# Will this change to a Trainium2 kernel pass its check?

The kernel runs 3 model parts in a row (ditxl, bertb, codegen350) on the 8 cores of one Trainium2 chip. It is written with Tile and Bass and kept as a source tree under src/, which a build step joins into one file. The check builds it, runs it in the instruction-level simulator with the race detector on, and compares the outputs with a reference. The source before the change passes.

## The change

~~~diff
--- a/src/codegen350/ff.py
+++ b/src/codegen350/ff.py
@@ -1,13 +1,13 @@
 from src.common import exchange
 from src.common.kernel import ACT
 from src.codegen350 import config as c
-from src.codegen350.load import COUNTS
+from src.common.stream import landed
 HID, SHARE, SUM = 3, (4, 5), 6
 def up(k, first, last_chunk):
     t, s, pe = k.t, k.s, k.pe
     ps = k.bank(HID)[:, : 4 * c.B].rearrange("p (m b) -> p m b", m=4)
     if first == 0:
-        pe.wait_ge(s.late_u, COUNTS["late_u"])
+        landed(k, pe, "c_wup")
     for m in range(first, last_chunk):
         for j in range(c.KC):
             last = pe.matmul(ps[:, m, :], t.c_wup[:, j, 128 * m : 128 * m + 128], t.c_hT[:, j, :], start=j == 0, stop=j == c.KC - 1)
--- a/src/codegen350/load.py
+++ b/src/codegen350/load.py
@@ -9,19 +9,16 @@
     return tile[:], src.rearrange("b h (p two) e -> (h p) b (two e)", two=2)
 def keys(k, i):
     issue(k, f"c_k{i}", piece(k, "k_past", i, (k.t.c_k0, k.t.c_k1, k.t.c_k2, k.t.c_k3)[i]))
-COUNTS = {"late_q": 48, "late_u": 32, "late_f": 16 * (2 + 2), "late_v": 64}
-def late(k, sem, dmas):
-    for dst, src in dmas:
-        k.sp.dma_start(dst, src).then_inc(sem, 16)
 def qkv(k):
-    late(k, k.s.late_q, [(k.t.c_wqkv[:, i], k.ins["codegen350_w_" + n].rearrange("(k p) n -> p k n", p=128)) for i, n in enumerate("qkv")])
-def ff(k, i):
-    dst, name = ((k.t.c_wup, "w_up"), (k.t.c_wdn, "w_down"))[i]
-    late(k, (k.s.late_u, k.s.late_f)[i], parts(dst, k.ins["codegen350_" + name].rearrange("(k p) n -> p k n", p=128), dst.shape[1] // 2))
-def values(k, i):
-    late(k, k.s.late_v, [piece(k, "v_past", i, (k.t.c_v0, k.t.c_v1, k.t.c_v2, k.t.c_v3)[i])])
-def out(k):
+    issue(k, "c_wqkv", *[(k.t.c_wqkv[:, i], k.ins["codegen350_w_" + n].rearrange("(k p) n -> p k n", p=128)) for i, n in enumerate("qkv")])
+def up(k, depth):
+    issue(k, "c_wup", *parts(k.t.c_wup, k.ins["codegen350_w_up"].rearrange("(k p) n -> p k n", p=128), 1), depth=depth)
+def down(k, depth):
+    issue(k, "c_wdn", *parts(k.t.c_wdn, k.ins["codegen350_w_down"].rearrange("(k p) n -> p k n", p=128), 1), depth=depth)
+def values(k, i, depth):
+    dst, src = piece(k, "v_past", i, (k.t.c_v0, k.t.c_v1, k.t.c_v2, k.t.c_v3)[i])
+    issue(k, f"c_v{i}", *parts(dst, src, 4), depth=depth)
+def out(k, depth):
     src = k.ins["codegen350_w_o"].rearrange("(h e) n -> e h n", h=2)
-    for i in range(2):
-        late(k, k.s.late_f, [(k.t.c_wo[64 * i : 64 * i + 64], src)])
+    issue(k, "c_wo", *[(k.t.c_wo[64 * i : 64 * i + 64], src) for i in range(2)], depth=depth)
 
--- a/src/codegen350/qkv.py
+++ b/src/codegen350/qkv.py
@@ -2,7 +2,7 @@
 from src.common.kernel import ALU
 from src.common.norm_t import Norm, affine, center, mean_pe, scaled, variance
 from src.codegen350 import config as c
-from src.codegen350.load import COUNTS
+from src.common.stream import landed
 BANKS = {"q": 4, "k": 6, "v": 7, "qr": 0, "kr": 6}
 STATS = (0, 4)
 def hand_over(k):
@@ -31,7 +31,7 @@
     for i, n in enumerate("qkv"):
         ps = k.bank(BANKS[n])[:, : c.B]
         if i == 0:
-            pe.wait_ge(s.late_q, COUNTS["late_q"])
+            landed(k, pe, "c_wqkv")
         for j in range(c.KC):
             if i == 0:
                 pe.wait_ge(s.cl_dve, 5 + j)
--- a/src/common/sems.py
+++ b/src/common/sems.py
@@ -1,6 +1,6 @@
 from src.common.stream import NAMES as STREAM
 COMMON = (
-    "su_pool su_fix enda got0 got1 end end2 late_q late_u late_f late_v sent sent_m1 sent_m2 sent_mix sent_h2 sent_h2b sent_hand sent_bmix sent_hc sent_ff sent_x1 sent_pair sent0 own0 sent1 "
+    "su_pool su_fix enda got0 got1 end end2 sent sent_m1 sent_m2 sent_mix sent_h2 sent_h2b sent_hand sent_bmix sent_hc sent_ff sent_x1 sent_pair sent0 own0 sent1 "
     "own1 sent2 own2 at_pe at_max at_row at_exp at_pv at_mix"
 ).split()
 DITXL = (
--- a/src/common/stream.py
+++ b/src/common/stream.py
@@ -2,12 +2,13 @@
 NAMES = [f"stream{i}" for i in range(RING)]
 def parts(dst, src, n):
     return [(dst[:, a : min(a + n, dst.shape[1])], src[:, a : min(a + n, dst.shape[1])]) for a in range(0, dst.shape[1], n)]
-def issue(k, name, *dmas):
+def issue(k, name, *dmas, depth=RING):
     marks = k.landed[name] = {}
     for dst, src in dmas:
         i = k.issued % RING
-        if k.counts[i]:
-            k.sp.wait_ge(k.ring[i], k.counts[i])
+        for w in {i, (k.issued - depth) % RING}:
+            if k.counts[w]:
+                k.sp.wait_ge(k.ring[w], k.counts[w])
         k.counts[i] += 16
         k.issued += 1
         marks[k.ring[i]] = k.counts[i]
--- a/src/plan.py
+++ b/src/plan.py
@@ -43,8 +43,7 @@
 assert received_end <= EARLY_AT + 2 * 6912 and early_end <= MIDDLE_AT and over_wo_end <= ff_at and over_up_end <= ff_at + 10368
 assert c_acts_end <= k2_at and acts_end <= FIRST_AT, (c_acts_end - k2_at, acts_end - FIRST_AT)
 assert FREE >= 0, FREE
-LOADED = {"late_f": {"c_wdn", "c_wo"}, "late_v": {"c_v0", "c_v1", "c_v2", "c_v3"}}
-LATE = LOADED["late_f"] | LOADED["late_v"]
+LATE = {"c_wdn", "c_wo", "c_v0", "c_v1", "c_v2", "c_v3"}
 NEW = {"c_nmax", "c_mrow", "c_ps", "c_dd", "c_u", "c_mix", "c_part"}
 SUM = {"c_pr", "c_blk", "c_y", "c_xo", "c_bdn", "ones", "ident"}
 FIRST = {n for n, *_ in PLAN} - LATE - NEW - SUM | {"ident", "ones", "c_xo", "c_bdn"}
--- a/src/schedule.py
+++ b/src/schedule.py
@@ -9,8 +9,7 @@
 from src.codegen350 import qkv as cqkv
 from src import stream_order as stream
 from src.codegen350 import load as gload
-from src.codegen350.load import COUNTS
-from src.plan import FIRST, LOADED, SECOND, SUM
+from src.plan import FIRST, LATE, SECOND, SUM
 from src.common import exchange, setup
 from src.common.warm import warm
 from src.ditxl import columns, down, heads, ln1, load, mod, oproj, out, own, qkv, stats, up
@@ -171,10 +170,11 @@
                     nc.sync.dma_start(out, src)
     used = lambda names: [v[:] for n, v in vars(t).items() if n in names]
     first = {(s.enda, 1): used(FIRST) + [k.psum[:]], (s.got0, 1): [k.y0[0][:, :], k.y1[:, :]]}
-    for n, tensors in LOADED.items():
-        first[getattr(s, n), COUNTS[n]] = used(tensors)
     with tc.tile_critical(name="layers", done=first):
         stream.stream(k)
+        for n in sorted(LATE):
+            for mark in k.landed[n].items():
+                first.setdefault(mark, []).extend(used({n}))
         start(k)
         ditxl(k)
         bertb(k)
--- a/src/stream_order.py
+++ b/src/stream_order.py
@@ -1,6 +1,7 @@
 from src.bertb import load as b
 from src.codegen350 import load as g
 from src.common.exchange import SENT
+from src.common.stream import landed
 from src.ditxl import load as d
 def stream(k):
     s, wait = k.s, k.sp.wait_ge
@@ -12,6 +13,9 @@
     g.keys(k, 2), g.keys(k, 3)
     wait(s.sent_mix, 3 * SENT)
     b.up(k, 0), b.up(k, 1)
+    g.up(k, 2)
+    wait(s.op1_pe, 4)
+    g.values(k, 1, 2), g.values(k, 2, 2)
     wait(s.sent_hand, 2 * SENT)
     b.down(k)
     g.keys(k, 0)
@@ -19,11 +23,10 @@
     g.keys(k, 1)
     wait(s.bo_pe, 3)
     g.qkv(k)
-    wait(s.sent_pair, SENT)
-    g.values(k, 1)
+    g.values(k, 3, 2)
+    wait(s.up_pe, 10)
+    g.values(k, 0, 2), g.down(k, 2)
     wait(s.sent_hc, SENT)
-    g.ff(k, 0)
-    g.values(k, 2), g.values(k, 3), g.values(k, 0)
-    g.ff(k, 1), g.out(k)
-    wait(s.late_v, 64)
+    g.out(k, 8)
+    landed(k, k.sp, "c_v0", "c_wdn", "c_wo")
 
~~~

## Review

The diff moves the loads of c_wqkv, c_wup, c_wdn, c_wo and c_v0 to c_v3 from late semaphores to the stream ring; c_v1 and c_v2 now come after a new wait on op1_pe, c_v0 and c_wdn after a new wait on up_pe. The first hunk of src/plan.py names LATE, so this look starts there: at which offsets do these tiles lie, and which other tiles share those bytes?

~~~text
$ cat -n src/plan.py | sed -n '1,60p'
1	from concourse import mybir
2	from src.common.arena import BASE, END, run
3	from src.bertb import plan as b
4	from src.codegen350 import plan as c
5	from src.ditxl import plan as d
6	BF, F32 = mybir.dt.bfloat16, mybir.dt.float32
7	f, z = "load", "cout"
8	CONST, at = run(
9	    0,
10	    ("ident", [128, 128], BF, f, z), ("ones", [128, 128], BF, f, z), ("ident_f", [128, 128], F32, f, z), ("eps6", [128, 1], F32, f, z), ("eps5", [128, 1], F32, f, z),
11	)
12	D_COLS, at = d.columns(at)
13	B_COLS, at = b.columns(at)
14	C_CONSTS, EARLY_AT = c.consts(at)
15	EARLY, MIDDLE_AT = d.early(EARLY_AT)
16	D_FF, b_ff_at = d.ff(EARLY_AT)
17	B_FF, c_wup_at = b.ff(b_ff_at)
18	C_WUP, early_end = c.wup(c_wup_at)
19	V3, _ = c.values(EARLY_AT, "bqkv", 3)
20	C_RECEIVED, received_end = c.received(EARLY_AT + 9216)
21	MIDDLE, ROWS_AT = d.middle(MIDDLE_AT)
22	ff_at = MIDDLE_AT + 20736
23	K1, v_at = c.key(MIDDLE_AT, 1, "upc")
24	V12, v_end = c.values(v_at, "upc", 1, 2)
25	B_ROWS, over_wo_end = b.rows(v_end)
26	B_OVER_UP, v0_at = b.over_up(ff_at)
27	V0, over_up_end = c.values(v0_at, "bup", 0)
28	ROWS, FIRST_AT = d.rows(ROWS_AT)
29	B_ACTS, acts_end = b.acts(ROWS_AT)
30	C_WO, _ = c.wo(ROWS_AT)
31	B_FIRST, k2_at = b.first(FIRST_AT)
32	D_MOD2, mod2_end = d.second_mod(k2_at - 18432)
33	assert mod2_end == k2_at
34	C_WQKV, at = c.wqkv(FIRST_AT)
35	C_WDN, at = c.wdn(at)
36	C_ACTS, c_acts_end = c.acts(at)
37	K2, k3_at = c.key(k2_at, 2, "load")
38	K3, k0_at = c.key(k3_at, 3, "load")
39	K0, end = c.key(k0_at, 0, "load")
40	PLAN = CONST + D_COLS + B_COLS + C_CONSTS + EARLY + D_FF + B_FF + C_WDN + C_WUP + V3 + C_RECEIVED + MIDDLE + V12 + B_ROWS + B_OVER_UP + V0
41	PLAN += ROWS + B_ACTS + C_WO + B_FIRST + D_MOD2 + C_WQKV + C_ACTS + K0 + K1 + K2 + K3
42	FREE = END - BASE - end
43	assert received_end <= EARLY_AT + 2 * 6912 and early_end <= MIDDLE_AT and over_wo_end <= ff_at and over_up_end <= ff_at + 10368
44	assert c_acts_end <= k2_at and acts_end <= FIRST_AT, (c_acts_end - k2_at, acts_end - FIRST_AT)
45	assert FREE >= 0, FREE
46	LOADED = {"late_f": {"c_wdn", "c_wo"}, "late_v": {"c_v0", "c_v1", "c_v2", "c_v3"}}
47	LATE = LOADED["late_f"] | LOADED["late_v"]
48	NEW = {"c_nmax", "c_mrow", "c_ps", "c_dd", "c_u", "c_mix", "c_part"}
49	SUM = {"c_pr", "c_blk", "c_y", "c_xo", "c_bdn", "ones", "ident"}
50	FIRST = {n for n, *_ in PLAN} - LATE - NEW - SUM | {"ident", "ones", "c_xo", "c_bdn"}
51	SECOND = NEW | LATE | {"c_sb", "c_nm", "c_p", "c_z", "c_v", "c_hid", "c_hrow", "c_pr", "ones", "ident"}
52	SECOND |= {"d_wdn", "d_hid", "d_part", "d_pr1", "d_mod", "d_r", "d_y", "d_out"}
~~~

Lines 19, 23-24, 27, 30 and 34-35 show shared bytes: c_v3 starts at EARLY_AT, c_v1 and c_v2 follow K1 at MIDDLE_AT, c_v0 follows B_OVER_UP, c_wo starts at ROWS_AT, c_wdn follows c_wqkv at FIRST_AT. Line 5 imports src/ditxl/plan.py. Which ditxl tiles lie in EARLY, D_FF, MIDDLE and ROWS, and at which sizes and phases?

~~~text
$ cat -n src/ditxl/plan.py | sed -n '1,80p'
1	from concourse import mybir
2	from src.common.arena import run
3	from src.ditxl.config import D, E, KC, L, M1, M2, NT, ROWS, T
4	BF, F32 = mybir.dt.bfloat16, mybir.dt.float32
5	def columns(at):
6	    col = [128, KC]
7	    return run(
8	        at,
9	        ("d_rows", [ROWS, 128], BF, "load", "ln1"), ("d_cols", [128, ROWS], F32, "ln1", "cattn"), ("d_bm", [128, M2], F32, "ln1", "attn"),
10	        ("d_rows1", [M1, 128], BF, "load", "ln1"), ("d_b1", [128, M1], F32, "ln1", "ln1"), ("d_cond", [2, 128], BF, "load", "ln1"), ("d_cc", [128, 2], F32, "ln1", "ln1"),
11	        ("d_th", [128, 2], F32, "ln1", "ln1"), ("d_half", [128, 2], F32, "ln1", "ln1"), ("d_silu", [128, 2], BF, "ln1", "attn"),
12	        ("d_m1", [128, M1], F32, "ln1", "ln1"), ("d_m1r", [KC, 2, 128], F32, "ln1", "ln1"), ("d_sel9", [KC, 8, KC], F32, "load", "load"), ("d_sel", [8 * KC, KC], F32, "load", "attn"),
13	        ("d_sh1", col, BF, "ln1", "qkv"), ("d_sc1", col, F32, "ln1", "qkv"),
14	        ("d_m2", [128, M2], F32, "qkv", "attn"), ("d_m2r", [KC, 4, 128], F32, "qkv", "attn"), ("d_bqk", [128, 4], F32, "qkv", "qkv"), ("d_bv", [1, 144], BF, "qkv", "qkv"),
15	        ("d_mod", [128, 4, KC], F32, "attn", "cattn"), ("d_mbo", col, F32, "attn", "oproj"), ("d_mbd", col, F32, "attn", "cattn"),
16	        ("d_st", [128, NT, 3, 6], F32, "ln1", "ln1"), ("d_mv", [128, NT, 2], F32, "ln1", "ln1"), ("d_rs", [128, NT], F32, "ln1", "ln1"),
17	        ("d_nmax", [128, 2 * NT], BF, "attn", "attn"), ("d_rec", [128, NT, 1], F32, "attn", "attn"),
18	    )
19	def early(at):
20	    x, at = run(at, ("d_x", [128, NT, D], BF, "load", "ln1"), ("d_xh", [128, 3, D], BF, "ln1", "ln1"))
21	    p, _ = run(x[0][3], ("d_pT", [128, 2, NT, T], BF, "attn", "attn"))
22	    qk, _ = run(x[0][3], ("d_qk", [128, NT, 288], BF, "qkv", "qkv"))
23	    xt, at = run(at, ("d_xT", [128, KC, T], BF, "ln1", "qkv"), ("d_wm1", [128, 128 * M1], BF, "load", "ln1"), ("d_wm1b", [16, 128 * M1], BF, "load", "ln1"))
24	    rest, at = run(
25	        at,
26	        ("d_ws", [128, 3, KC, 144], BF, "ln1", "qkv"), ("d_wqkv", [128, 3, KC, 144], BF, "load", "qkv"),
27	        *((f"d_{n}T{h}", [128, T], BF, "load", "attn") for n in "qk" for h in range(2)), ("d_vA", [128, NT, 2, E + 1], BF, "load", "attn"),
28	    )
29	    return x + p + qk + xt + rest, at
30	def second_mod(at):
31	    return run(at, ("d_wm2", [128, 128 * M2], BF, "load", "attn"), ("d_wm2b", [16, 128 * M2], BF, "load", "attn"))
32	def middle(at):
33	    return run(at, ("d_wo", [128, KC, D], BF, "load", "oproj"), ("d_wup", [128, KC, 576], BF, "load", "boproj"), ("d_wdn", [128, 5, D], BF, "load", "cqkv"))
34	def rows(at):
35	    ch, f = [128, 2, KC, L], "oproj"
36	    first, mid = run(
37	        at,
38	        ("d_mix", [128, NT, 144], BF, "attn", "attn"), ("d_mr", [L, 2, 8, 144], BF, "load", f), ("d_xo", [2 * L, D], BF, "load", f),
39	        ("d_xb", ch, F32, "attn", f), ("d_mT", ch, BF, f, f), ("d_rb", ch, BF, f, f), ("d_c", ch, BF, f, f),
40	        ("d_sq", ch, BF, f, f), ("d_rstd", [128, 2, L], F32, f, f), ("d_t", ch, BF, f, f),
41	    )
42	    blocks, _ = run(mid, ("d_m1a", [8 * KC, 2, 128], F32, "load", "ln1"), ("d_m2a", [8 * KC, 4, 128], F32, "load", "attn"))
43	    last, end = run(
44	        mid,
45	        ("d_h2", ch, BF, f, "upn"), ("d_out", [L, 2, D], BF, "upn", "cattn"), ("d_r", ch, F32, f, "cattn"), ("d_y", ch, BF, "dnc", "cattn"),
46	    )
47	    return first + blocks + last, end
48	def ff(at):
49	    every = [128, 8, KC, L]
50	    return run(
51	        at,
52	        ("d_h2a0", every, BF, "oproj", "upn"), ("d_pr0", every, BF, "oproj", "upn"), ("d_h2a1", every, BF, "oproj", "boproj"),
53	        ("d_hid", [128, 5, 384], BF, "upc", "cqkv"), ("d_part", every, BF, "dnc", "cattn"), ("d_pr1", every, BF, "oproj", "cattn"),
54	    )
~~~

Lines 19, 23-24, 26-27 and 30 of src/plan.py place c_v3, c_v1, c_v2, c_v0 and c_wo over regions of the other models, through functions of src/codegen350/plan.py and src/bertb/plan.py. Which sizes and which phases do the tiles of these two plans have?

~~~text
$ grep -rnE . src/codegen350/plan.py
1:from concourse import mybir
2:from src.common.arena import run
3:from src.codegen350.config import B, D, KC, OWN, PIECE, XC
4:BF, F32 = mybir.dt.bfloat16, mybir.dt.float32
5:CACHE = [128, PIECE, 128]
6:def consts(at):
7:    f, z = "load", "cout"
8:    return run(
9:        at,
10:        ("c_rot", [128, 128], BF, f, z), ("c_rot4", [128, 4, 128], BF, f, z), ("c_swap", [128, 64, 2], BF, f, z), ("c_row", [1, 2, 128], F32, f, z), ("c_cs", [1, 2, 16], BF, f, z),
11:        ("c_one", [1, 1], F32, f, z), ("c_csc", [128, 2], F32, f, z), ("c_hrow", [1, 2, 128], BF, f, z),
12:        ("c_bdn", [1, 128], BF, f, z),
13:    )
14:def key(at, i, first):
15:    return run(at, (f"c_k{i}", CACHE, BF, first, "cattn"))
16:def received(at):
17:    return run(at, ("c_ya", [128, 8, XC, OWN], BF, "boproj", "cqkv"), ("c_yo", [128, XC, OWN], BF, "bdn", "bout"))
18:def values(at, first, *pieces):
19:    return run(at, *((f"c_v{i}", CACHE, BF, first, "cattn") for i in pieces))
20:def wo(at):
21:    return run(at, ("c_wo", [128, 2, D], BF, "battn", "cout"))
22:def wqkv(at):
23:    return run(at, ("c_wqkv", [128, 3, KC, 128], BF, "bup", "cqkv"))
24:def wup(at):
25:    return run(at, ("c_wup", [128, KC, 512], BF, "oproj", "cattn"))
26:def wdn(at):
27:    return run(at, ("c_wdn", [128, 4, D], BF, "bup", "cout"))
28:def acts(at):
29:    f, x, h = "bdn", [128, XC, B], [128, B]
30:    return run(
31:        at,
32:        ("c_x", x, BF, "bout", "cout"), ("c_c", x, BF, "cqkv", "cqkv"), ("c_sq", x, BF, "cqkv", "cqkv"), ("c_rstd", h, F32, "cqkv", "cqkv"),
33:        ("c_t", x, BF, "cqkv", "cqkv"), ("c_hT", [128, KC, B], BF, "cqkv", "cattn"),
34:        ("c_q", h, BF, "cqkv", "cattn"), ("c_k", h, BF, "cqkv", "cattn"), ("c_v", [64, 2, B], BF, "cqkv", "cattn"), ("c_qbd", [128, 4, B], BF, "cqkv", "cattn"),
35:        ("c_z", [64, 2, B], BF, "cqkv", "cattn"), ("c_sb", [128, 2, B], BF, "cattn", "cattn"), ("c_nm", [B, 2], F32, "cattn", "cattn"),
36:        ("c_nmax", [B, 2], BF, "cattn", "cattn"), ("c_mrow", [1, 2, B], BF, "cattn", "cattn"), ("c_p", [128, 4, B], BF, f, "cattn"),
37:        ("c_ps", [128, 2, B], F32, "cattn", "cattn"), ("c_dd", [128, 2, B], F32, "cattn", "cattn"), ("c_u", [64, 2, B], F32, "cattn", "cattn"), ("c_mix", [128, 2, B], BF, "cattn", "cout"),
38:        ("c_hid", [128, 4, B], BF, "cattn", "cout"), ("c_xo", h, BF, "cqkv", "cout"), ("c_part", [B, D], BF, "cout", "cout"),
39:        ("c_pr", [B, 8, 128], BF, "cqkv", "cout"), ("c_blk", [B, 128], BF, "cout", "cout"), ("c_y", [B, 8, 128], BF, "cqkv", "cout"),
40:    )
~~~

d_wo ends with oproj and d_wup with boproj, both in MIDDLE, while d_h2a0 and d_pr0 in D_FF end with upn. Hazards opened: c_v1 and c_v2 over d_wo behind op1_pe 4, c_v0 over d_wup behind up_pe 10, c_v3 over d_h2a0, c_wup over EARLY, c_wdn over B_FIRST, c_wo over ROWS, and blocked SP waits. What is the complete old order in src/stream_order.py, named by the diff?

~~~text
$ cat -n src/stream_order.py | sed -n '1,32p'
1	from src.bertb import load as b
2	from src.codegen350 import load as g
3	from src.common.exchange import SENT
4	from src.ditxl import load as d
5	def stream(k):
6	    s, wait = k.s, k.sp.wait_ge
7	    d.first(k)
8	    d.second(k)
9	    b.wo(k)
10	    wait(s.sent_m2, SENT)
11	    b.first(k)
12	    g.keys(k, 2), g.keys(k, 3)
13	    wait(s.sent_mix, 3 * SENT)
14	    b.up(k, 0), b.up(k, 1)
15	    wait(s.sent_hand, 2 * SENT)
16	    b.down(k)
17	    g.keys(k, 0)
18	    wait(s.sent_bmix, SENT)
19	    g.keys(k, 1)
20	    wait(s.bo_pe, 3)
21	    g.qkv(k)
22	    wait(s.sent_pair, SENT)
23	    g.values(k, 1)
24	    wait(s.sent_hc, SENT)
25	    g.ff(k, 0)
26	    g.values(k, 2), g.values(k, 3), g.values(k, 0)
27	    g.ff(k, 1), g.out(k)
28	    wait(s.late_v, 64)
~~~

The plans showed d_wo live to oproj and d_wup to boproj, with c_v1, c_v2 and c_v0 placed above them. The new waits in the diff of src/stream_order.py stand on op1_pe 4 and up_pe 10, besides landed for c_v0, c_wdn and c_wo; the wait on bo_pe 3 was there before. Where in src/ do these semaphores, d_wo, d_wup, d_h2a0 and d_pr0 appear, and who increments or reads them?

~~~text
$ grep -rnE 'op1_pe|up_pe|bo_pe|d_wo\b|d_wup|d_h2a|d_pr0|h2a|sent_hc|sent_pair' src
src/ditxl/down.py:32:    exchange.scatter(k, (t.d_pr0, t.d_pr1)[u][:, :, f, :], t.d_part[:, :, f, :], getattr(s, f"x_ff_{u}{p}"), "R p S m l -> S p R m l", s.sent_ff)
src/ditxl/down.py:48:        mm = pe.matmul(ps, t.ident[:], (t.d_pr0, t.d_pr1)[u][:, r, f, :], start=r == 0, stop=r == 7)
src/ditxl/plan.py:33:    return run(at, ("d_wo", [128, KC, D], BF, "load", "oproj"), ("d_wup", [128, KC, 576], BF, "load", "boproj"), ("d_wdn", [128, 5, D], BF, "load", "cqkv"))
src/ditxl/plan.py:52:        ("d_h2a0", every, BF, "oproj", "upn"), ("d_pr0", every, BF, "oproj", "upn"), ("d_h2a1", every, BF, "oproj", "boproj"),
src/ditxl/up.py:9:        landed(k, pe, "d_wup")
src/ditxl/up.py:15:            last = pe.matmul(k.bank(BANKS[m])[:n, :384], t.d_wup[:, j, 128 * m : 128 * m + n], t.d_h2a0[:, :, j, :], start=j == 0, stop=j == c.KC - 1)
src/ditxl/up.py:17:            last.then_inc(s.up_pe, 1)
src/ditxl/up.py:23:    act.wait_ge(s.up_pe, 5 * u + m + 1)
src/ditxl/up.py:32:        last = pe.matmul(k.bank(bank)[:n, :384], t.d_wup[:, j, 128 * m : 128 * m + n], t.d_h2a1[:, :, j, :], start=j == 0, stop=j == c.KC - 1)
src/ditxl/up.py:34:        last.then_inc(s.up_pe, 1)
src/ditxl/load.py:48:    issue(k, "d_wo", *parts(t.d_wo, kp(g("w_o")), 2))
src/ditxl/load.py:51:    issue(k, "d_wup", *parts(t.d_wup, kp(g("w_up")), 3))
src/ditxl/oproj.py:16:    return ((s.op0_pe, s.op0_dve, s.op0_act), (s.op1_pe, s.op1_dve, s.op1_act))[u]
src/ditxl/oproj.py:34:            landed(k, pe, "d_wo")
src/ditxl/oproj.py:40:                last = pe.matmul(out[:, c.L * m : c.L * m + c.L], t.d_wo[:, j, 128 * f : 128 * f + 128], t.d_mT[:, u, j, :], start=j == 0, stop=j == c.KC - 1)
src/ditxl/oproj.py:64:        exchange.gather(k, (t.d_h2a0, t.d_h2a1)[u][:, :, f, :], t.d_h2[:, u, f, :], getattr(s, f"x_h2_{u}{p}"), "R p k l -> S p R k l", (s.sent_h2, s.sent_h2b)[u])
src/schedule.py:123:    k.pool.wait_ge(k.s.sent_hc, exchange.SENT)
src/common/exchange.py:5:LAST = {"sent": 2, "sent_m1": 1, "sent_m2": 1, "sent_mix": 3, "sent_h2": 3, "sent_h2b": 3, "sent_hand": 2, "sent_bmix": 1, "sent_hc": 1, "sent_ff": 6, "sent_x1": 1, "sent_pair": 1}
src/common/sems.py:3:    "su_pool su_fix enda got0 got1 end end2 late_q late_u late_f late_v sent sent_m1 sent_m2 sent_mix sent_h2 sent_h2b sent_hand sent_bmix sent_hc sent_ff sent_x1 sent_pair sent0 own0 sent1 "
src/common/sems.py:9:    "op0_pe op0_dve op0_act op1_pe op1_dve op1_act x_h2_00 x_h2_01 x_h2_02 x_h2_10 x_h2_11 x_h2_12 up_pe up_act dn_pe dn_dve x_ff_00 x_ff_01 "
src/common/sems.py:13:    "rows_b bc_pe bc_dve bf_dve x_hand0 x_hand1 bq_pe bq_act bq_dve x_bmix bo_pe bo_dve bo_act bu_pe bu_act "
src/stream_order.py:20:    wait(s.bo_pe, 3)
src/stream_order.py:22:    wait(s.sent_pair, SENT)
src/stream_order.py:24:    wait(s.sent_hc, SENT)
src/bertb/ff.py:13:        (t.b_shp[:], t.b_sh[:], s.x_pair1, s.sent_pair, [(s.bs_dve, 1), (s.bu_act, 4)]),
src/bertb/oproj.py:21:    last.then_inc(s.bo_pe, 1)
src/bertb/oproj.py:22:    dve.wait_ge(s.bo_pe, 1)
src/bertb/oproj.py:32:        last.then_inc(s.bo_pe, 1)
src/bertb/oproj.py:33:        dve.wait_ge(s.bo_pe, 2 + g)
src/bertb/oproj.py:38:    return Norm(t.b_r[:], t.b_rb[:], t.b_c[:], t.b_sq[:], t.b_rstd[:], t.b_t[:], t.eps5[:], c.D, STATS, (s.bo_pe, s.bo_dve, s.bo_act), {"pe": 3, "dve": 2, "act": 0})
src/codegen350/qkv.py:12:    exchange.gather(k, k.t.c_ya[:], k.t.c_yo[:], k.s.x_hand_c, "R p k l -> S p R k l", k.s.sent_hc)
~~~

The grep shows d_wo read at src/ditxl/oproj.py line 40, d_wup read at src/ditxl/up.py lines 15 and 32, and up_pe increments at lines 17 and 34. c_v1 and c_v2 now follow op1_pe 4, the semaphore returned by oproj.py line 16. Does its fourth increment come after the last read of d_wo for u equal to 1, and how do the groups f divide the pieces?

~~~text
$ cat -n src/ditxl/oproj.py | sed -n '12,66p'
12	    for u, rows, at, sem in ((0, slice(64, 112), slice(0, c.FRONT), s.x_mix0), (0, slice(112, 128), slice(c.FRONT, c.L), s.x_mix0), (1, slice(0, 64), slice(0, c.L), s.x_mix1)):
13	        exchange.scatter(k, t.d_mr[at, u], t.d_mix[rows], sem, "R (S a) j f -> S (a j) R f", s.sent_mix)
14	def sems(k, u):
15	    s = k.s
16	    return ((s.op0_pe, s.op0_dve, s.op0_act), (s.op1_pe, s.op1_dve, s.op1_act))[u]
17	def turn(k, u):
18	    t, s, pe, dve = k.t, k.s, k.pe, k.dve
19	    op_pe, op_dve, _ = sems(k, u)
20	    mr = t.d_mr[:, u].rearrange("p r f -> p (r f)")
21	    ps = k.bank(TURN[u], dt=BF)[:, : c.KC * c.L].rearrange("p (f l) -> p f l", l=c.L)
22	    pe.wait_ge((s.x_mix0, s.x_mix1)[u], (2 - u) * exchange.RECV)
23	    for f in range(c.KC):
24	        last = pe.transpose(ps[:, f, :], mr[:, 128 * f : 128 * f + 128], t.ident[: c.L, : c.L])
25	    last.then_inc(op_pe, 1)
26	    dve.wait_ge(op_pe, 1)
27	    dve.tensor_tensor(t.d_mT[:, u], ps, t.d_cols[:, c.B_V : c.B_V + 9].unsqueeze(2).to_broadcast([128, c.KC, c.L]), ALU.add).then_inc(op_dve, 1)
28	def project(k, u, first=0, last_group=3):
29	    t, pe, dve = k.t, k.pe, k.dve
30	    op_pe, op_dve, _ = sems(k, u)
31	    if first == 0:
32	        pe.wait_ge(op_dve, 1)
33	        if u == 0:
34	            landed(k, pe, "d_wo")
35	    for g in range(first, last_group):
36	        out = k.bank(GROUP[u][g])
37	        for m in range(3):
38	            f = 3 * g + m
39	            for j in range(c.KC):
40	                last = pe.matmul(out[:, c.L * m : c.L * m + c.L], t.d_wo[:, j, 128 * f : 128 * f + 128], t.d_mT[:, u, j, :], start=j == 0, stop=j == c.KC - 1)
41	        last.then_inc(op_pe, 1)
42	        dve.wait_ge(op_pe, 2 + g)
43	        for m in range(3):
44	            f = 3 * g + m
45	            last = dve.scalar_tensor_tensor(t.d_r[:, u, f, :], out[:, c.L * m : c.L * m + c.L], t.d_mod[:, 0, f : f + 1], t.d_xb[:, u, f, :], ALU.mult, ALU.add)
46	        last.then_inc(op_dve, 1)
47	def ln2(k, u):
48	    t = k.t
49	    base = {"pe": 4, "dve": 1, "act": 0}
50	    return Norm(t.d_r[:, u], t.d_rb[:, u], t.d_c[:, u], t.d_sq[:, u], t.d_rstd[:, u], t.d_t[:, u], t.eps6[:], c.D, STATS[u], sems(k, u), base)
51	def ln2_start(k, u):
52	    m = ln2(k, u)
53	    copies(k, m, 3), mean_pe(k, m, 3), center(k, m, 3)
54	def ln2_end(k, u):
55	    m, t = ln2(k, u), k.t
56	    variance(k, m, 3), scaled(k, m, 3), affine(k, m, 3, t.d_h2[:, u], t.d_mod[:, 2, :], t.d_mod[:, 1, :])
57	def send_h2(k, u):
58	    t, s = k.t, k.s
59	    for p in range(c.PIECES):
60	        k.pool.wait_ge(sems(k, u)[1], 6 + 3 * p + 3)
61	        if p and u == 0:
62	            k.pool.wait_ge(s.sent_h2, exchange.SENT * p)
63	        f = slice(3 * p, 3 * p + 3)
64	        exchange.gather(k, (t.d_h2a0, t.d_h2a1)[u][:, :, f, :], t.d_h2[:, u, f, :], getattr(s, f"x_h2_{u}{p}"), "R p k l -> S p R k l", (s.sent_h2, s.sent_h2b)[u])
~~~

Lines 15 and 32 of src/ditxl/up.py read d_wup and the same line 15 reads d_h2a0, which c_v3 overlays; c_v0 now follows up_pe 10. Do ten increments mean that both passes over d_wup have ended, and which order does the tensor engine follow between them?

~~~text
$ cat -n src/ditxl/up.py | sed -n '1,40p'
1	from src.common import exchange
2	from src.common.kernel import ACT
3	from src.common.stream import landed
4	from src.ditxl import config as c
5	BANKS = (1, 2, 3, 6, 7)
6	def up(k, p, first=0, last_hidden=5):
7	    t, s, pe = k.t, k.s, k.pe
8	    if p == 0 and first == 0:
9	        landed(k, pe, "d_wup")
10	    if first == 0:
11	        pe.wait_ge(getattr(s, f"x_h2_0{p}"), exchange.RECV)
12	    for m in range(first, last_hidden):
13	        n = c.CHUNKS[m]
14	        for j in range(3 * p, 3 * p + 3):
15	            last = pe.matmul(k.bank(BANKS[m])[:n, :384], t.d_wup[:, j, 128 * m : 128 * m + n], t.d_h2a0[:, :, j, :], start=j == 0, stop=j == c.KC - 1)
16	        if p == c.PIECES - 1:
17	            last.then_inc(s.up_pe, 1)
18	    if p == c.PIECES - 1:
19	        for m in range(5):
20	            gelu(k, 0, m, BANKS[m])
21	def gelu(k, u, m, bank):
22	    t, s, act, n = k.t, k.s, k.act, c.CHUNKS[m]
23	    act.wait_ge(s.up_pe, 5 * u + m + 1)
24	    act.activation(t.d_hid[:n, m, :], k.bank(bank)[:n, :384], ACT.Gelu_apprx_tanh, bias=t.d_cols[:n, c.B_UP + m : c.B_UP + m + 1]).then_inc(s.up_act, 1)
25	def late(k, m, bank, first=0, last_chunk=c.KC):
26	    t, s, pe, n = k.t, k.s, k.pe, c.CHUNKS[m]
27	    if m == 0:
28	        for p in range(c.PIECES):
29	            pe.wait_ge(getattr(s, f"x_h2_1{p}"), exchange.RECV)
30	        k.act.wait_ge(s.dn_pe, 9)
31	    for j in range(first, last_chunk):
32	        last = pe.matmul(k.bank(bank)[:n, :384], t.d_wup[:, j, 128 * m : 128 * m + n], t.d_h2a1[:, :, j, :], start=j == 0, stop=j == c.KC - 1)
33	    if last_chunk == c.KC:
34	        last.then_inc(s.up_pe, 1)
~~~

The grep places bo_pe increments in the bertb layer and up_pe increments in src/ditxl/up.py, so a wait for up_pe 10 behind bo_pe 3 depends on the order in which the layers are emitted. The diff hunk of src/schedule.py names that file. In which order are oproj, up, the bertb phases and codegen350 emitted on the tensor engine?

~~~text
$ cat -n src/schedule.py | sed -n '60,135p'
60	    oproj.turn(k, 0), oproj.project(k, 0)
61	    bqkv.columns(k, 7)
62	    oproj.turn(k, 1)
63	    oproj.ln2_start(k, 0)
64	    oproj.project(k, 1, 0, 1)
65	    oproj.ln2_end(k, 0), oproj.send_h2(k, 0)
66	    oproj.project(k, 1, 1)
67	    k.pe.wait_ge(k.s.op0_act, 5)
68	    keys.turns(k, 0, (6, 7, 3))
69	    warm(k, 1, 5)
70	    up.up(k, 0, 0, 2)
71	    oproj.ln2_start(k, 1)
72	    keys.turned(k, k.pe, 3)
73	    up.up(k, 0, 2)
74	    oproj.ln2_end(k, 1), oproj.send_h2(k, 1)
75	    k.act.preload_act_table(ACT.Gelu_apprx_tanh)
76	    up.up(k, 1), up.up(k, 2)
77	    bqkv.fixed(k)
78	    down.residual(k, 0)
79	    down.down(k, 0, 0, 3), down.send(k, 0, 0)
80	    down.down(k, 0, 3, 6), down.send(k, 0, 1)
81	    down.down(k, 0, 6, 9)
82	    down.total(k, 0, 0), bqkv.hand_over(k, 0)
83	    down.total(k, 0, 1), bqkv.hand_over(k, 1), down.send(k, 0, 2)
84	    rot.masks(k), rot.rows(k)
85	    up.late(k, 0, 1), up.gelu(k, 1, 0, 1)
86	    k.act.preload_act_table_set("natural_log_exp_and_others")
87	    rot.rotation(k, 3)
88	def bertb(k):
89	    bqkv.products(k), bqkv.empty(k)
90	    k.pe.wait_ge(k.s.cr_dve, rot.COLUMNS)
91	    late = lambda m, bank, *span: lambda: up.late(k, m, bank, *span)
92	    bheads.run(k, lambda: (down.total(k, 0, 2), boproj.residual(k)), {
93	        ("q",): late(1, 2, 0, 3), ("v",): late(1, 2, 3, 6), ("T0", 0): late(1, 2, 6), ("T0", 1): late(2, 3, 0, 2), ("T0", 2): late(2, 3, 2, 4), ("row",): late(2, 3, 4, 7), ("T1", 0): late(2, 3, 7),
94	    })
95	    boproj.send_mix(k, 8)
96	    k.pe.wait_ge(k.s.at_mix, 8)
97	    k.pe.wait_ge(k.s.up_act, 6)
98	    keys.turns(k, 3, (6, 7, 0))
99	    up.late(k, 3, 1)
100	    keys.turned(k, k.pe, 6)
101	    boproj.project(k)
102	    boproj.ln_start(k)
103	    k.pe.wait_ge(k.s.bo_dve, 2)
104	    up.late(k, 4, 0)
105	    boproj.ln_end(k), ff.exchange_pair(k)
106	    k.act.preload_act_table(ACT.Gelu_apprx_tanh)
107	    up.gelu(k, 1, 1, 2), up.gelu(k, 1, 2, 3), up.gelu(k, 1, 3, 1), up.gelu(k, 1, 4, 0)
108	    ff.up(k), ff.residual(k)
109	    k.act.preload_act_table_set("natural_log_exp_and_others")
110	    ff.down(k)
111	    down.down(k, 1, 0, 1)
112	    ff.ln_start(k)
113	    down.down(k, 1, 1, 2)
114	    ff.ln_end(k), rot.zeros(k)
115	    cqkv.hand_over(k)
116	    down.down(k, 1, 2, 3)
117	    keys.turns(k, 6, (0, 4, 5))
118	    k.pe.wait_ge(k.s.bd_act, 4)
119	    bout.rows(k, 6)
120	    down.down(k, 1, 3, 4)
121	    k.pe.wait_ge(k.s.br_act, 1)
122	    out.rows(k, 0)
123	    k.pool.wait_ge(k.s.sent_hc, exchange.SENT)
124	    down.send(k, 1, 0)
125	    keys.turned(k, k.pe, 8)
126	def codegen350(k):
127	    cqkv.ln_start(k)
128	    down.down(k, 1, 4, 5)
129	    cqkv.ln_end(k)
130	    k.pe.wait_ge(k.s.cl_act, 2)
131	    k.pe.wait_ge(k.s.dn_dve, 14)
132	    keys.turned(k, k.pe, 9)
133	    for r, bank in ((9, 5), (10, 2), (11, 1)):
134	        keys.up(k, r, bank)
135	    keys.back(k, 10, 2)
~~~

Line 41 of src/ditxl/oproj.py adds one per group after the transpose, so op1_pe 4 follows the last d_wo matmul; src/ditxl/up.py lines 17 and 34 make ten only after both d_wup passes; src/schedule.py lines 99 to 104 emit the last one beside boproj. c_wdn over B_FIRST and c_wo over B_ACTS are still open. Which tiles and phases does src/bertb/plan.py, imported by src/plan.py, give these regions?

~~~text
$ grep -rnE . src/bertb/plan.py
1:from concourse import mybir
2:from src.common.arena import run
3:from src.bertb.config import D, E, HC, KC, L, NT, ROWS, T, V
4:BF, F32 = mybir.dt.bfloat16, mybir.dt.float32
5:def columns(at):
6:    return run(at, ("b_rows", [ROWS, 128], BF, "load", "qkv"), ("b_cols", [128, ROWS], F32, "qkv", "cout"), ("b_up", [HC, 128], BF, "load", "bup"))
7:def first(at):
8:    return run(
9:        at,
10:        ("b_wqkv", [128, 3, KC, 128], BF, "load", "bqkv"), ("b_wo", [128, KC, D], BF, "load", "boproj"), ("b_pT", [128, 2, NT, T], BF, "battn", "battn"),
11:        ("b_wup", [128, KC, 128 * HC], BF, "oproj", "bup"),
12:    )
13:def ff(at):
14:    return run(at, ("b_wdn", [128, HC, D], BF, "oproj", "bdn"))
15:def rows(at):
16:    return run(at, ("b_out", [L, D], BF, "bout", "bout"))
17:def over_up(at):
18:    return run(at, ("b_hid", [128, V, L], BF, "bup", "bdn"))
19:def acts(at):
20:    ch = [128, KC, L]
21:    return run(
22:        at,
23:        ("b_xa", [128, 8, KC, L], BF, "upc", "bqkv"),
24:        *((f"b_{n}{h}", [128, T], BF, "upc", "battn") for n in ("qT", "kT") for h in range(2)),
25:        ("b_vT", [128, T], BF, "bqkv", "bqkv"), ("b_vA", [128, NT, 2, E + 1], BF, "upc", "battn"),
26:        ("b_nmax", [128, 2 * NT], BF, "battn", "battn"), ("b_rec", [128, NT, 1], F32, "battn", "battn"),
27:        ("b_mix", [128, NT, 128], BF, "battn", "battn"), ("b_mr", [L, 8, 128], BF, "upc", "boproj"), ("b_mT", ch, BF, "boproj", "boproj"),
28:        ("b_xb", ch, F32, "bqkv", "bdn"), ("b_r", ch, F32, "boproj", "bdn"), ("b_rb", ch, BF, "boproj", "bdn"), ("b_c", ch, BF, "boproj", "bdn"),
29:        ("b_sq", ch, BF, "boproj", "bdn"), ("b_rstd", [128, L], F32, "boproj", "bdn"), ("b_t", ch, BF, "boproj", "bdn"),
30:        ("b_x1", ch, BF, "boproj", "bdn"), ("b_y", ch, BF, "bdn", "bout"),
31:        ("b_x1p", ch, BF, "boproj", "bdn"), ("b_sh", ch, BF, "bdn", "bdn"), ("b_shp", ch, BF, "boproj", "bdn"),
32:    )
~~~

src/bertb/plan.py gives B_FIRST b_wqkv to bqkv, b_wo to boproj, b_pT to battn and b_wup to bup, while src/schedule.py line 108 reaches ff.up after up_pe 10 can be met. Which values have the dimensions that size these tiles and the caches, and how do issue, landed and run work?

~~~text
$ grep -rnE '^(B|D|E|KC|HC|NT|T|L|V|PIECE|XC|OWN|RING|ROWS|PIECES)\b.*=|^def (run|landed|issue)|ring\[|k\.landed\[|t\.b_wup|t\.b_wo\b|t\.b_pT|BASE\b.*=|at \+=' src
src/ditxl/config.py:1:D, T, E, FF = 1152, 768, 72, 4608
src/ditxl/config.py:2:KC = 9
src/ditxl/config.py:3:NT = 6
src/ditxl/config.py:8:L, FRONT, BACK = 48, 36, 12
src/ditxl/config.py:10:PIECES = 3
src/ditxl/heads.py:8:def run(k):
src/common/arena.py:3:BASE, END = 16512, 229344
src/common/arena.py:13:def run(at, *entries):
src/common/arena.py:17:        at += nbytes(shape, dtype)
src/common/arena.py:22:        assert BASE + e <= END and a <= z, (n, e)
src/common/stream.py:1:RING = 8
src/common/stream.py:5:def issue(k, name, *dmas):
src/common/stream.py:6:    marks = k.landed[name] = {}
src/common/stream.py:10:            k.sp.wait_ge(k.ring[i], k.counts[i])
src/common/stream.py:13:        marks[k.ring[i]] = k.counts[i]
src/common/stream.py:14:        k.sp.dma_start(dst, src).then_inc(k.ring[i], 16)
src/common/stream.py:15:def issue_by_rank(k, name, sem, before, count, dmas_of):
src/common/stream.py:16:    k.landed[name] = {sem: before + 16 * count}
src/common/stream.py:22:def landed(k, engine, *names):
src/common/stream.py:24:        for sem, count in k.landed[n].items():
src/plan.py:28:ROWS, FIRST_AT = d.rows(ROWS_AT)
src/bertb/ff.py:34:                last = pe.matmul(at(q, i), t.b_wup[:, j, 128 * m : 128 * m + 128], x[:, j, :], start=False, stop=j == c.KC - 1, skip_group_check=True)
src/bertb/config.py:1:D, T, E, FF = 768, 384, 64, 3072
src/bertb/config.py:2:KC, NT, L = 6, 3, 48
src/bertb/config.py:6:HC = 12
src/bertb/config.py:7:V = 2 * HC
src/bertb/load.py:22:    issue(k, "b_wo", *parts(k.t.b_wo, k.ins["bertb_w_o"].rearrange("(k p) n -> p k n", p=128), 3))
src/bertb/load.py:25:    issue(k, f"b_wup{i}", *parts(k.t.b_wup[:, f], k.ins["bertb_w_up"].rearrange("(k p) n -> p k n", p=128)[:, f], 1))
src/bertb/heads.py:5:BASE = dict(pe=4 * N + 4, max=2 * N, row=4, exp=2 * N, pv=2, mix=4)
src/bertb/heads.py:7:def run(k, between, hooks):
src/bertb/heads.py:9:    a = attn.Heads(c.NT, c.E, c.AUG, c.SCALE, qkv.BANKS, O_BANKS, (t.b_qT0, t.b_qT1), (t.b_kT0, t.b_kT1), t.b_vA, t.b_pT, t.b_nmax, t.b_rec, t.b_mix, BASE)
src/bertb/oproj.py:31:                last = pe.matmul(out[:, c.L * m : c.L * m + c.L], t.b_wo[:, j, 128 * f : 128 * f + 128], t.b_mT[:, j, :], start=j == 0, stop=j == c.KC - 1)
src/codegen350/config.py:1:D, B, E = 1024, 96, 64
src/codegen350/config.py:2:OWN = 12
src/codegen350/config.py:3:KC, XC = 8, 6
src/codegen350/config.py:7:PIECE = 24
~~~

The dimensions close the sizes: c_wdn covers bytes 6144 to 14336 of B_FIRST, as 3*8*128*2 and 4*1024*2, before b_wup at 4608+9216+4608 = 18432; c_v0 stays within d_wup, c_v1 and c_v2 within d_wo, c_v3 (24*128*2 = 6144) within d_h2a0's 6912. How does tile_critical of the diff's src/schedule.py hunk treat done when it is filled late and a tile has several marks?

~~~text
$ grep -rnE 'tile_critical|\bdone\b' lib/concourse
(library or docs, not printed)
~~~

The grep shows in lib/concourse/tile_rust.pyi, lines 849 to 854, that the type of done is a dict from pairs of a semaphore and a count to lists of AP. Open is the risk of marks added after tile_critical is entered. Is done read at entry or at exit, and may one tensor stand under several marks?

~~~text
$ cat -n lib/concourse/tile_rust.pyi | sed -n '846,925p'
(library or docs, not printed)
~~~

The stub lines read did not show whether done is read at entry or exit, nor whether a tensor may have several marks; that risk stays open. The memory hazards of c_v1, c_v2 and c_v0 come out closed on the printed offsets and increments. The remaining question for the check is whether the changed kernel runs clean.

## Verdict

1. Late loads move to the stream ring, most of them behind earlier waits than before; sent_hc guarded most of them before.
2. c_v1 and c_v2 (MIDDLE_AT+6144 to 18432) lie in d_wo (20736 bytes). src/ditxl/oproj.py lines 25 and 41 make op1_pe 4 the last d_wo matmul. Closed.
3. c_v0 (2304 to 8448 in d_wup's 10368) follows up_pe 10: five increments at src/ditxl/up.py line 17, five at line 34. Closed.
4. c_v3 (6144 bytes) lies in d_h2a0 (6912), whose reads at up.py line 15 precede boproj on the tensor engine (src/schedule.py lines 70-101). Closed.
5. c_wdn (FIRST_AT+6144 to 14336) meets b_wo and b_pT, and ends before b_wup at 18432. bo_pe 3 likely ends the b_wo reads, as the norm base 3 and the wait 2+g suggest; b_pT's reads likely end earlier.
6. c_wup follows sent_mix, whose scatters carry all 128 rows of d_mix; attention reads below it have likely ended. c_wo keeps sent_hc, and the dropped sent_pair concerns b_sh, likely beyond c_wo's 4096 bytes.
7. Deadlock: up_pe 10 needs src/schedule.py lines 85-104, with keys loaded ahead; likely no cycle.
8. Open: done gains marks inside the body, several per tile; the stub is silent. It weighs most, and likely works.

Forecast: passes.

## The check

~~~text
tile_stack_ditxl_bertb_codegen350.py: 43 modules, 1944 lines
Relative error of output 0 in the simulator: 2.536e-03
Relative error of output 1 in the simulator: 5.819e-03
Relative error of output 2 in the simulator: 7.355e-03
1 passed
~~~

## What the pass rests on

The check passed, so the late marks in done did no harm, though the result does not show why. The candidate is the wait for op1_pe 4 in src/stream_order.py, which stands before the loads of c_v1 and c_v2 over d_wo. Where in lib/concourse is RaceCondition raised, and by order or by time?

~~~text
$ grep -rnE 'RaceCondition|race_detector|happens.before|vector clock' lib/concourse
(library or docs, not printed)
~~~

The wait for op1_pe 4 is to be judged against whatever else orders the stream behind the projection. The changed src/stream_order.py is now in place. Which waits stand ahead of the loads of c_v1 and c_v2, and does any other of them follow the last read of d_wo?

~~~text
$ cat -n src/stream_order.py | sed -n '1,34p'
1	from src.bertb import load as b
2	from src.codegen350 import load as g
3	from src.common.exchange import SENT
4	from src.common.stream import landed
5	from src.ditxl import load as d
6	def stream(k):
7	    s, wait = k.s, k.sp.wait_ge
8	    d.first(k)
9	    d.second(k)
10	    b.wo(k)
11	    wait(s.sent_m2, SENT)
12	    b.first(k)
13	    g.keys(k, 2), g.keys(k, 3)
14	    wait(s.sent_mix, 3 * SENT)
15	    b.up(k, 0), b.up(k, 1)
16	    g.up(k, 2)
17	    wait(s.op1_pe, 4)
18	    g.values(k, 1, 2), g.values(k, 2, 2)
19	    wait(s.sent_hand, 2 * SENT)
20	    b.down(k)
21	    g.keys(k, 0)
22	    wait(s.sent_bmix, SENT)
23	    g.keys(k, 1)
24	    wait(s.bo_pe, 3)
25	    g.qkv(k)
26	    g.values(k, 3, 2)
27	    wait(s.up_pe, 10)
28	    g.values(k, 0, 2), g.down(k, 2)
29	    wait(s.sent_hc, SENT)
30	    g.out(k, 8)
31	    landed(k, k.sp, "c_v0", "c_wdn", "c_wo")
~~~

The last result shows, for the question of what else stands ahead, that line 17 of src/stream_order.py is the one wait before c_v1 and c_v2 on the semaphore of the projection; the grep did not show whether the detector works by order or by time. This try is to find whether the kernel fails without line 17, and how.

c_v1 and c_v2 lie at bytes 6144 to 18432 from MIDDLE_AT, inside d_wo, which the tensor engine reads at src/ditxl/oproj.py line 40. The fourth increment of op1_pe marks the last of those matmuls. The waits ahead of line 17 in this file stand on sent_m2 and sent_mix, and the mix is sent before it is projected. Without line 17 the loads of v_past may overwrite d_wo while the matmuls still read it, with nothing that orders the two accesses.

~~~diff
--- a/src/stream_order.py
+++ b/src/stream_order.py
@@ -14,7 +14,6 @@
     wait(s.sent_mix, 3 * SENT)
     b.up(k, 0), b.up(k, 1)
     g.up(k, 2)
-    wait(s.op1_pe, 4)
     g.values(k, 1, 2), g.values(k, 2, 2)
     wait(s.sent_hand, 2 * SENT)
     b.down(k)
~~~

The check fails with a data race, RaceCondition, between a DMA write of c_v1 or c_v2 on the SP queue and a tensor engine matmul that reads d_wo; no deadlock is expected.

~~~text
tile_stack_ditxl_bertb_codegen350.py: 43 modules, 1943 lines
E   concourse.bass_interp.WorkerRaceCondition: Worker process crashed during simulation: 2 (exit code 1), 7 (exit code 1)
E   Worker 2 raised bass_rust.RaceCondition: Single-core race (core 1)
E   READ(timed_kernel/d_wo_165) without proper synchronization with prior op WRITE(timed_kernel/c_v1_168) that updates stream0 to 96, but this READ only waited on stream0 >= 32. The prior op is SDMA packets on HWDGE queue of SP (qSPDynamicHW) engines 0,1,2,3,4,5,6,7,8,9,10,11,12,13,14,15 (#48 on engine 0).
E   Prior Instruction I-1622 :  SP DMACopy wait:S[stream6]>=80 out=[dt.bfloat16@timed_kernel/c_v1_168_set:[[3072, 128], [128, 4], [1, 128]]] in=[dt.bfloat16@codegen350_v_past_set+393216:[[128, 128], [16384, 4], [1, 128]]] queue=qSPDynamicHW mode=Copy oob_is_err=True cce_op=AluOpType.bypass single_packet=False ant_dge_precooked=True  update:S[stream0]+=16 layer=timed_kernel
E   Current Instruction I-2687 :  PE Matmult out=[dt.float32@banks_set+512:[[4096, 128], [1, 48]]] in=[dt.bfloat16@timed_kernel/d_mT_177_set+144:[[864, 128], [1, 48]], dt.bfloat16@timed_kernel/d_wo_165_set+3456:[[10368, 128], [1, 128]]] start_tensor_calc=False stop_tensor_calc=False tile_size=(128, 128) tile_position=(0, 0)  layer=timed_kernel
E   Prior WRITE AP: PhysicalAccessPattern(ap=[[3072, 128], [128, 4], [1, 128]], offset=0, dtype=dt.bfloat16, dynamic_ap_info=None, memref='timed_kernel/c_v1_168', memsetref='timed_kernel/c_v1_168_set', shape_register=None, bass_ap=None)
E   Current READ AP: PhysicalAccessPattern(ap=[[10368, 128], [1, 128]], offset=3456, dtype=dt.bfloat16, dynamic_ap_info=None, memref='timed_kernel/d_wo_165', memsetref='timed_kernel/d_wo_165_set', shape_register=None, bass_ap=None)
E   Shadow view of prior WRITE:884
E   Shadow view of current READ:975
E   Prior Instruction Traceback:
E     File "test_sim_stack_ditxl_bertb_codegen350.py", line 1161, in test_tile_stack_ditxl_bertb_codegen350
E       _rtest()
E     File "test_sim_stack_ditxl_bertb_codegen350.py", line 867, in test_tile_stack_ditxl_bertb_codegen350
E       _ret = tile_stack_ditxl_bertb_codegen350_kernel(tc, ins, outs)
E     File "src/main.py:29, in tile_stack_ditxl_bertb_codegen350_kernel
E       schedule__program(k)
E     File "src/schedule.py:174, in schedule__program
E       stream_order__stream(k)
E     File "src/stream_order.py:17, in stream_order__stream
E       codegen350_load__values(k, 1, 2), codegen350_load__values(k, 2, 2)
E     File "src/codegen350/load.py:20, in codegen350_load__values
E       common_stream__issue(k, f"c_v{i}", *common_stream__parts(dst, src, 4), depth=depth)
E     File "src/common/stream.py:15, in common_stream__issue
E       k.sp.dma_start(dst, src).then_inc(k.ring[i], 16)
E   Current Instruction Traceback:
E     File "test_sim_stack_ditxl_bertb_codegen350.py", line 1161, in test_tile_stack_ditxl_bertb_codegen350
E       _rtest()
E     File "test_sim_stack_ditxl_bertb_codegen350.py", line 867, in test_tile_stack_ditxl_bertb_codegen350
E       _ret = tile_stack_ditxl_bertb_codegen350_kernel(tc, ins, outs)
E     File "src/main.py:29, in tile_stack_ditxl_bertb_codegen350_kernel
E       schedule__program(k)
E     File "src/schedule.py:179, in schedule__program
E       schedule__ditxl(k)
E     File "src/schedule.py:59, in schedule__ditxl
E       ditxl_oproj__turn(k, 0), ditxl_oproj__project(k, 0)
E     File "src/ditxl/oproj.py:40, in ditxl_oproj__project
E       last = pe.matmul(out[:, ditxl_config__L * m : ditxl_config__L * m + ditxl_config__L], t.d_wo[:, j, 128 * f : 128 * f + 128], t.d_mT[:, u, j, :], start=j == 0, stop=j == ditxl_config__KC - 1)
E   caused by RuntimeError: in instruction I-2687: OpDebugInfo(OpDebugInfoData { op_name: None, tensorizer_id: None, filename: Some("tile_stack_ditxl_bertb_codegen350.py"), lineno: Some(1594), bass_funcname: Some("ditxl_oproj__project"), kernel_name: Some("test_tile_stack_ditxl_bertb_codegen350:timed_kernel"), 
E   (The other workers' errors are in this exception's `raised`, and on stderr.)
1 failed
~~~

## Why

In src/plan.py, c_v1 and c_v2 share bytes with d_wo, which the tensor engine reads at src/ditxl/oproj.py line 40. The changed src/stream_order.py waits for op1_pe 4 before loading them; lines 25 and 41 of src/ditxl/oproj.py make that count follow the last projection group of the second pass. With only this wait removed, the check raised RaceCondition on core 1: a d_wo matmul of the first pass, project(k, 0), read without synchronization with the SP queue's write of c_v1. The runs do not isolate the waits on up_pe 10 or bo_pe 3, the load of c_wup, or the marks added to done inside the body.

Loading c_v1 over d_wo held behind the waits on bo_pe 3 and sent_pair in the old source and behind op1_pe 4 in the changed one, and raced with none of them ahead.

Read before the verdict: src/plan.py:1-60, src/ditxl/plan.py:1-80, src/stream_order.py:1-32, src/ditxl/oproj.py:12-66, src/ditxl/up.py:1-40, src/schedule.py:60-135, lib/concourse/tile_rust.pyi:846-925.
